# Will this change to a Trainium2 kernel pass its check?

The kernel runs 3 model parts in a row (fnetb, mingru, cerebras) on the 8 cores of one Trainium2 chip. It is written with Tile and Bass and kept as a source tree under src/, which a build step joins into one file. The check builds it, runs it in the instruction-level simulator with the race detector on, and compares the outputs with a reference. The source before the change passes.

## The change

~~~diff
--- a/src/common/exchange.py
+++ b/src/common/exchange.py
@@ -29,16 +29,18 @@
             pool.sem_inc(landed, total if rank else total - sum(engines.values()))
             pool.sem_inc(left, total - engines[rank] if rank else total)
     env.sends += 1
-def broadcast(env, dst, src, **pattern):
+def broadcast(env, pairs, **pattern):
     tc, sent = env.tc, env.nc.gpsimd.remote_dma_broadcast_local_sem_inc
-    with tc.collective(replica_groups=CORES, shared_outs=[dst], sems=2) as cc:
-        landed, left = cc.sems[0], cc.sems[1]
-        inc = cc.remote_dma_broadcast_einops(dst, src, remote_sem=landed, local_sem=left, **pattern)
-        cc.wait_inc(left, sent, acquire_for_writing=[src])
-        cc.wait_inc(landed, inc, acquire=[dst])
-    env.arena.sent(dst, src)
-def gather(env, dst, src):
-    broadcast(env, dst, src, repeat="R p f -> S p R f")
+    with tc.collective(replica_groups=CORES, shared_outs=[dst for dst, _ in pairs], sems=2 * len(pairs)) as cc:
+        for i, (dst, src) in enumerate(pairs):
+            landed, left = cc.sems[2 * i], cc.sems[2 * i + 1]
+            inc = cc.remote_dma_broadcast_einops(dst, src, remote_sem=landed, local_sem=left, **pattern)
+            cc.wait_inc(left, sent, acquire_for_writing=[src])
+            cc.wait_inc(landed, inc, acquire=[dst])
+    for dst, src in pairs:
+        env.arena.sent(dst, src)
+def gather(env, pairs):
+    broadcast(env, pairs, repeat="R p f -> S p R f")
 def swap(env, dst, src):
-    broadcast(env, dst, src, rearrange="R p S f -> S p R f")
+    broadcast(env, [(dst, src)], rearrange="R p S f -> S p R f")
 
--- a/src/common/rows.py
+++ b/src/common/rows.py
@@ -3,12 +3,14 @@
 HALVES = (slice(0, 384), slice(384, 768))
 def own(pid):
     return ((LATE, bass.ds(pid * 112 + 128, 112)), (EARLY, bass.ds(pid * 16, 16)))
-def blocks(hT, kd):
-    view = hT[:].rearrange("p r (k t) -> p k r t", k=kd)
+def blocks(parts):
+    views = [t[:].rearrange("p r (k t) -> p k r t", t=128) for t in parts]
+    per = parts[0].shape[2] // 128
+    view = lambda k: views[k // per][:, k % per]
     return [
-        (128, lambda ap: ap.rearrange("p (r t) -> p r t", r=8), lambda k: view[:, k, :, EARLY]),
-        (448, lambda ap: ap.rearrange("p (r t) -> p r t", r=4), lambda k: view[:, k, 0:4, LATE]),
-        (448, lambda ap: ap.rearrange("p (r t) -> p r t", r=4), lambda k: view[:, k, 4:8, LATE]),
+        (128, lambda ap: ap.rearrange("p (r t) -> p r t", r=8), lambda k: view(k)[:, :, EARLY]),
+        (448, lambda ap: ap.rearrange("p (r t) -> p r t", r=4), lambda k: view(k)[:, 0:4, LATE]),
+        (448, lambda ap: ap.rearrange("p (r t) -> p r t", r=4), lambda k: view(k)[:, 4:8, LATE]),
     ]
 def places(z, b):
     return [z[:, :, b, EARLY], z[:, 0:4, b, LATE], z[:, 4:8, b, LATE]]
--- a/src/mingru/flow.py
+++ b/src/mingru/flow.py
@@ -3,11 +3,12 @@
 from src.common.rows import EARLY
 from src.mingru import gates, load, mlp
 def share(env):
-    exchange.gather(env, env.arena["m.hT"][:], env.arena["f.hT"][:].rearrange("p k t -> p (k t)"))
-    env.stream.rest(env.arena["m.hT"][:])
+    half = env.arena["f.hT"][:].rearrange("p (i k) t -> p i (k t)", i=2)
+    exchange.gather(env, [(env.arena[f"m.hT{i}"][:], half[:, i, :]) for i in range(2)])
+    env.stream.rest(env.arena["m.hT1"][:])
 def scan(env):
     gates.bias(env)
-    gates.gates(env, (0, 1, 2, 3, 4, 5))
+    gates.gates(env)
     flat = [env.arena[n][:].rearrange("p r b t -> p r (b t)") for n in ("m.zall", "m.z")]
     exchange.swap(env, *flat)
     env.stream.rest(flat[0])
--- a/src/mingru/gates.py
+++ b/src/mingru/gates.py
@@ -1,6 +1,6 @@
 from concourse import mybir
 from src.common import pe
-from src.common.pipeline import Banks, Pipeline
+from src.common.pipeline import Pipeline
 from src.common.rows import blocks, places
 from src.mingru.config import KD, NB, P
 ALU = mybir.AluOpType
@@ -44,19 +44,41 @@
         product = lambda: nc.vector.scalar_tensor_tensor(z, shape(self.trail), 0.25, shape(self.side), ALU.mult, ALU.mult)
         self.zed = self.dve(product, self.scanned, self.sided)
         return self.fed
-NAMES = ("hT", "wy", "wf", "wu", "bf", "T", "keep", "feed", "trail", "ty", "side", "last", "z")
-def gates(env, banks):
+NAMES = ("hT0", "hT1", "wy", "wf", "wu", "bf", "T", "keep", "feed", "trail", "ty", "side", "last", "early", "z")
+GROUPS = [(b, w) for b in range(NB) for w in ("wy", "wf", "wu")]
+def gates(env):
     a = env.arena
-    tiles = [a.bank(b, (P, 448)) for b in banks]
-    with Pipeline(env, "gates", [*(a[f"m.{n}"] for n in NAMES), a["k.cols"], a["k.numbers"], *tiles]) as p:
-        ring, before = Banks(p, tiles), [None] * NB
-        for i, (n, shape, rhs) in enumerate(blocks(a["m.hT"], KD)):
-            for b in range(NB):
-                cols = Columns(env, p, i, b, n, shape, before[b])
-                for w, gate in (("wy", cols.side_gate), ("wf", cols.keep_gate), ("wu", cols.scan)):
-                    slot, bank = ring.take()
-                    pairs = [(a[f"m.{w}"][:, k, b * P : (b + 1) * P], rhs(k)) for k in range(KD)]
-                    product = p.step("pe", pe.chain(env, shape(bank[:, 0:n]), pairs))
-                    ring.read_by(slot, gate(bank[:, 0:n], product))
-                before[b] = cols
+    wide = [a.bank(b, (P, 448)) for b in range(6)]
+    narrow = [a.bank(6 + i, (P, 4, 128)) for i in range(2)]
+    (n0, shape0, rhs0), (n1, shape1, rhs1), (_, _, rhs2) = blocks([a["m.hT0"], a["m.hT1"]])
+    with Pipeline(env, "gates", [*(a[f"m.{n}"] for n in NAMES), a["k.cols"], a["k.numbers"], *wide, *narrow]) as p:
+        def product(out, g, rhs, ks, start, stop):
+            b, w = GROUPS[g]
+            pairs = [(a[f"m.{w}"][:, k, b * P : (b + 1) * P], rhs(k)) for k in ks]
+            return pe.chain(env, out, pairs, start=start, stop=stop, skip_group_check=True)
+        first = [narrow[g // 4][:, g % 4, :] for g in range(6)]
+        second = [bank[:] for bank in wide]
+        for part, ks in enumerate((range(0, KD // 2), range(KD // 2, KD))):
+            marks = [p.step("pe", product(shape0(first[g]), g, rhs0, ks, part == 0 and g % 4 == 0, part == 1)) for g in range(6)]
+            marks += [p.step("pe", product(shape1(second[g]), g, rhs1, ks, part == 0, part == 1)) for g in range(6)]
+        early, copies = a["m.early"], []
+        for i, (bank, last) in enumerate(zip(narrow, (marks[3], marks[5]))):
+            n = min(4, 6 - 4 * i)
+            p.wait("act", last)
+            copies.append(p.step("act", env.nc.scalar.copy(early[:, 4 * i : 4 * i + n, :], bank[:, 0:n, :])))
+        taken = [early[:, g, :] for g in range(6)]
+        before = consume(env, p, 0, (n0, shape0), taken, [copies[g // 4] for g in range(6)], [None] * NB)[1]
+        readers, before = consume(env, p, 1, (n1, shape1), second, marks[6:12], before)
+        marks = []
+        for g in range(6):
+            p.wait("pe", readers[g])
+            marks.append(p.step("pe", product(shape1(second[g]), g, rhs2, range(KD), True, True)))
+        consume(env, p, 2, (n1, shape1), second, marks, before)
+def consume(env, p, i, columns, banks, products, before):
+    readers, now = [], []
+    for b in range(NB):
+        now.append(Columns(env, p, i, b, *columns, before[b]))
+        for j, gate in enumerate((now[b].side_gate, now[b].keep_gate, now[b].scan)):
+            readers.append(gate(banks[3 * b + j], products[3 * b + j]))
+    return readers, now
 
--- a/src/mingru/plan.py
+++ b/src/mingru/plan.py
@@ -8,9 +8,10 @@
     *[Buf(f"m.w{n}{c}", (128, KD, FF // CHUNKS), BF16) for n in ("gate", "up") for c in range(CHUNKS)],
     *[Buf(f"m.wdown{c}", (128, PER, D), BF16) for c in range(CHUNKS)],
     Buf("m.bf", (P, NB), F32),
-    Buf("m.hT", (128, 8, D), BF16),
+    *[Buf(f"m.hT{i}", (128, 8, D // 2), BF16) for i in range(2)],
     *[Buf(f"m.{t}", (P, NB, 448), F32) for t in ("T", "keep", "feed", "trail", "ty")],
     Buf("m.side", (P, NB, 448), BF16),
+    Buf("m.early", (P, 6, 128), F32),
     Buf("m.last", (P, NB), F32),
     Buf("m.z", (P, 8, NB, 128), BF16),
     Buf("m.zall", (P, 8, NB, 128), BF16),
~~~

## Review

The change splits m.hT into two tiles, sends them in one collective with four semaphores, and reorders the gate products. The question is where the names m.hT, gather, broadcast, swap, blocks, Banks and f.hT occur in src, so that every reader of a renamed tile is listed.

~~~text
$ grep -rnE 'm\.hT|f\.hT|\.hT|gather\(|broadcast\(|swap\(|blocks|Banks|gates\(|\"hT' src
src/schedule.py:30:    m_load.gates(env)
src/common/rehearse.py:33:    def to_broadcast(self, shape):
src/common/rows.py:6:def blocks(hT, kd):
src/common/wide.py:3:def hidden(env, blocks, product, finish, hidT, ring, flips):
src/common/wide.py:8:    for i in blocks:
src/common/exchange.py:32:def broadcast(env, dst, src, **pattern):
src/common/exchange.py:40:def gather(env, dst, src):
src/common/exchange.py:41:    broadcast(env, dst, src, repeat="R p f -> S p R f")
src/common/exchange.py:42:def swap(env, dst, src):
src/common/exchange.py:43:    broadcast(env, dst, src, rearrange="R p S f -> S p R f")
src/common/pe.py:10:def flip(env, ring, blocks, rows=128):
src/common/pe.py:11:    n = blocks[0].free_size()
src/common/pe.py:12:    bank = ring.take((128, len(blocks), rows), BF16)
src/common/pe.py:13:    for i, b in enumerate(blocks):
src/common/pe.py:33:            env.nc.tensor.matmul(out[:], ident[:], ident[:].unsqueeze(1).to_broadcast([128, 4, 128]), start=True, stop=True)
src/common/pipeline.py:29:class Banks:
src/fnetb/mlp.py:3:from src.common.pipeline import Banks, Pipeline
src/fnetb/mlp.py:21:        ring, marks = Banks(p, tiles), []
src/fnetb/plan.py:25:    Buf("f.hT", (128, KD, 128), BF16),
src/fnetb/norms.py:31:    pe.flip_scaled(env, ring, hn[:], a["f.hT"], "mingru_g_a")
src/mingru/gates.py:3:from src.common.pipeline import Banks, Pipeline
src/mingru/gates.py:4:from src.common.rows import blocks, places
src/mingru/gates.py:47:NAMES = ("hT", "wy", "wf", "wu", "bf", "T", "keep", "feed", "trail", "ty", "side", "last", "z")
src/mingru/gates.py:48:def gates(env, banks):
src/mingru/gates.py:52:        ring, before = Banks(p, tiles), [None] * NB
src/mingru/gates.py:53:        for i, (n, shape, rhs) in enumerate(blocks(a["m.hT"], KD)):
src/mingru/flow.py:6:    exchange.gather(env, env.arena["m.hT"][:], env.arena["f.hT"][:].rearrange("p k t -> p (k t)"))
src/mingru/flow.py:7:    env.stream.rest(env.arena["m.hT"][:])
src/mingru/flow.py:10:    gates.gates(env, (0, 1, 2, 3, 4, 5))
src/mingru/flow.py:12:    exchange.swap(env, *flat)
src/mingru/mlp.py:3:from src.common.pipeline import Banks, Pipeline
src/mingru/mlp.py:31:        ring, marks, gated = Banks(p, tiles), [], None
src/mingru/plan.py:11:    Buf("m.hT", (128, 8, D), BF16),
src/mingru/load.py:2:def gates(env):
src/cerebras/plan.py:13:    Buf("c.hT", (128, KD, NB), BF16),
src/cerebras/attend.py:12:    nc.vector.tensor_copy(twice[:].rearrange("b h u (p w) -> b h (u p) w", w=VRUN), p[:].unsqueeze(3).to_broadcast([NB, NH, 128, VRUN]))
src/cerebras/qkv.py:16:        pe.scaled(env, a["c.hT"][:, k, :], bank[:, k % 6, :], col("cerebras_g_a", k), col("cerebras_b_a", k), "act" if k % 2 else "dve")
src/cerebras/qkv.py:23:        pe.chain(env, flat, [(a["c.hT"][:, k, :], a[f"c.w{n}"][:, k, :]) for k in range(KD)], start=False)
~~~

m.hT is declared at plan.py line 11, is the destination of the gather at flow.py line 6, is passed to stream.rest at line 7, and is used by the gates at gates.py line 53 (and through "hT" in NAMES, line 47). The question is how the original gates.py shapes the products, the scan and the final z write.

~~~text
$ cat -n src/mingru/gates.py | sed -n '1,64p'
1	from concourse import mybir
2	from src.common import pe
3	from src.common.pipeline import Banks, Pipeline
4	from src.common.rows import blocks, places
5	from src.mingru.config import KD, NB, P
6	ALU = mybir.AluOpType
7	ACT = mybir.ActivationFunctionType
8	def bias(env):
9	    env.nc.vector.tensor_scalar(env.arena["m.bf"][:], env.consts.col("mingru_b_f"), 1.5, 0.5, ALU.add, ALU.mult)
10	class Columns:
11	    def __init__(self, env, p, i, b, n, shape, before):
12	        a = env.arena
13	        self.env, self.p, self.i, self.b, self.n, self.shape, self.before = env, p, i, b, n, shape, before
14	        self.T, self.keep, self.feed, self.trail, self.ty, self.side = (a[f"m.{t}"][:, b, 0:n] for t in ("T", "keep", "feed", "trail", "ty", "side"))
15	    def act(self, ins, *marks):
16	        self.p.wait("act", *marks)
17	        return self.p.step("act", ins())
18	    def dve(self, ins, *marks):
19	        self.p.wait("dve", *marks)
20	        return self.p.step("dve", ins())
21	    def gone(self, name):
22	        return getattr(self.before, name) if self.before else None
23	    def side_gate(self, y, product):
24	        nc = self.env.nc
25	        t = self.act(lambda: nc.scalar.activation(self.ty, y, ACT.Tanh, scale=0.5), product, self.gone("sided"))
26	        self.sided = self.dve(lambda: nc.vector.scalar_tensor_tensor(self.side, self.ty, 1.0, y, ALU.add, ALU.mult), t, self.gone("zed"))
27	        return self.sided
28	    def keep_gate(self, f, product):
29	        nc, a, b = self.env.nc, self.env.arena, self.b
30	        t = self.act(lambda: nc.scalar.activation(self.T, f, ACT.Tanh, bias=a["m.bf"][:, b : b + 1], scale=0.5), product, self.gone("fed"))
31	        half = self.env.consts.number[0.5][0:P]
32	        self.kept = self.act(lambda: nc.scalar.activation(self.keep, self.T, ACT.Identity, bias=half, scale=0.5), t, self.gone("scanned"))
33	        self.rest = self.dve(lambda: nc.vector.tensor_scalar(self.T, self.T, -1.0, 1.0, ALU.mult, ALU.add), self.kept)
34	        return t
35	    def scan(self, u, product):
36	        nc, last, b = self.env.nc, self.env.arena["m.last"][:, self.b : self.b + 1], self.b
37	        bias = self.env.consts.col("mingru_b_u", b)
38	        self.fed = self.dve(lambda: nc.vector.scalar_tensor_tensor(self.feed, u, bias, self.T, ALU.add, ALU.mult), product, self.rest, self.gone("scanned"))
39	        first = last if self.before else 0.0
40	        run = lambda: nc.vector.tensor_tensor_scan(self.trail, self.keep, self.feed, first, ALU.mult, ALU.add)
41	        self.scanned = self.dve(run, self.fed, self.kept, self.gone("carried"), self.gone("zed"))
42	        self.carried = self.dve(lambda: nc.vector.tensor_copy(last, self.trail[:, self.n - 1 : self.n]), self.scanned)
43	        z, shape = places(self.env.arena["m.z"], b)[self.i], self.shape
44	        product = lambda: nc.vector.scalar_tensor_tensor(z, shape(self.trail), 0.25, shape(self.side), ALU.mult, ALU.mult)
45	        self.zed = self.dve(product, self.scanned, self.sided)
46	        return self.fed
47	NAMES = ("hT", "wy", "wf", "wu", "bf", "T", "keep", "feed", "trail", "ty", "side", "last", "z")
48	def gates(env, banks):
49	    a = env.arena
50	    tiles = [a.bank(b, (P, 448)) for b in banks]
51	    with Pipeline(env, "gates", [*(a[f"m.{n}"] for n in NAMES), a["k.cols"], a["k.numbers"], *tiles]) as p:
52	        ring, before = Banks(p, tiles), [None] * NB
53	        for i, (n, shape, rhs) in enumerate(blocks(a["m.hT"], KD)):
54	            for b in range(NB):
55	                cols = Columns(env, p, i, b, n, shape, before[b])
56	                for w, gate in (("wy", cols.side_gate), ("wf", cols.keep_gate), ("wu", cols.scan)):
57	                    slot, bank = ring.take()
58	                    pairs = [(a[f"m.{w}"][:, k, b * P : (b + 1) * P], rhs(k)) for k in range(KD)]
59	                    product = p.step("pe", pe.chain(env, shape(bank[:, 0:n]), pairs))
60	                    ring.read_by(slot, gate(bank[:, 0:n], product))
61	                before[b] = cols
~~~

The question here is what Pipeline's step, wait and constructor do, since the new loop no longer goes through Banks.

~~~text
$ cat -n src/common/pipeline.py | sed -n '1,60p'
1	from dataclasses import dataclass
2	@dataclass(frozen=True)
3	class Mark:
4	    who: str
5	    count: int
6	class Pipeline:
7	    def __init__(self, env, name, tensors):
8	        self.env, self.name, self.tensors = env, name, tensors
9	        self.engines = {"pe": env.nc.tensor, "act": env.nc.scalar, "dve": env.nc.vector}
10	        self.sems, self.counts, self.seen, self.done = env.pipeline_sems(), dict.fromkeys(self.engines, 0), {}, {}
11	    def __enter__(self):
12	        self.section = self.env.tc.tile_critical(name=self.name, done=self.done)
13	        self.section.__enter__()
14	        return self
15	    def __exit__(self, *error):
16	        if error[0] is None:
17	            whole = [t[:] for t in self.tensors]
18	            self.done.update({(self.sems[who], n): whole for who, n in self.counts.items() if n})
19	        return self.section.__exit__(*error)
20	    def step(self, who, ins):
21	        ins.then_inc(self.sems[who], 1)
22	        self.counts[who] += 1
23	        return Mark(who, self.counts[who])
24	    def wait(self, who, *marks):
25	        for mark in marks:
26	            if mark is not None and self.seen.get((who, mark.who), 0) < mark.count:
27	                self.engines[who].wait_ge(self.sems[mark.who], mark.count)
28	                self.seen[who, mark.who] = mark.count
29	class Banks:
30	    def __init__(self, pipeline, tiles):
31	        self.pipeline, self.tiles, self.readers, self.turn = pipeline, tiles, [()] * len(tiles), 0
32	    def take(self):
33	        slot = self.turn % len(self.tiles)
34	        self.turn += 1
35	        self.pipeline.wait("pe", *self.readers[slot])
36	        return slot, self.tiles[slot]
37	    def read_by(self, slot, *marks):
38	        self.readers[slot] = marks
~~~

Original gates.py takes each bank from a six-slot ring and waits for its last reader before reuse; Pipeline orders only by marks and hands its tensor list to the section. The products go through pe.chain. The question is whether chain accepts start, stop and skip_group_check, and which flags reach each matmul.

~~~text
$ cat -n src/common/pe.py | sed -n '1,50p'
1	from concourse import mybir
2	from src.common.arena import BF16
3	ACT = mybir.ActivationFunctionType
4	ALU = mybir.AluOpType
5	def chain(env, out, pairs, start=True, stop=True, **kw):
6	    pairs = list(pairs)
7	    for i, (lhsT, rhs) in enumerate(pairs):
8	        last = env.nc.tensor.matmul(out, lhsT, rhs, start=start and i == 0, stop=stop and i == len(pairs) - 1, **kw)
9	    return last
10	def flip(env, ring, blocks, rows=128):
11	    n = blocks[0].free_size()
12	    bank = ring.take((128, len(blocks), rows), BF16)
13	    for i, b in enumerate(blocks):
14	        env.nc.tensor.transpose(bank[0:n, i, :], b, env.consts.ident[0:rows, 0:rows])
15	    return bank
16	def scaled(env, out, in_, scale, bias=None, on="act"):
17	    nc = env.nc
18	    if on == "act":
19	        return nc.scalar.activation(out, in_, ACT.Identity, bias=0.0 if bias is None else bias, scale=scale)
20	    if bias is None:
21	        return nc.vector.tensor_scalar_mul(out, in_, scale)
22	    return nc.vector.tensor_scalar(out, in_, scale, bias, ALU.mult, ALU.add)
23	def flip_scaled(env, ring, x, out, gain, bias=None, rows=None):
24	    rows, col = rows or x.shape[0], env.consts.col
25	    bank = flip(env, ring, [x[:, k : k + 128] for k in range(0, x.free_size(), 128)], x.shape[0])
26	    for k in range(bank.shape[1]):
27	        scaled(env, out[:, k, :], bank[:, k, 0:rows], col(gain, k), col(bias, k) if bias else None, "act" if k % 2 else "dve")
28	def keep_warm(env, bank, us):
29	    n = int(us * 0.7 / 0.22)
30	    if n > 0:
31	        out, ident = env.arena.bank(bank, (128, 4, 128)), env.consts.ident
32	        for _ in range(n):
33	            env.nc.tensor.matmul(out[:], ident[:], ident[:].unsqueeze(1).to_broadcast([128, 4, 128]), start=True, stop=True)
~~~

The grep showed the call m_load.gates(env) at schedule.py line 30. The question is the whole order of calls, which places the sends and the banks in time.

~~~text
$ cat -n src/schedule.py | sed -n '1,60p'
1	from src.cerebras import attend, flow as cerebras, keys, load as c_load
2	from src.common import exchange, pe
3	from src.common.arena import Ring
4	from src.common.fill import Fill, Wait
5	from src.common.rows import EARLY, LATE
6	from src.fnetb import flow as fnetb, load as f_load
7	from src.mingru import flow as mingru, load as m_load
8	CHAIN, KEYS = (0, 1, 2, 3), (6, 7)
9	class Rows:
10	    def __init__(self, env, i, own):
11	        self.env, self.own, self.out, self.rows = env, env.arena[own], env.outs[i], env.arena[f"o.rows{i}"]
12	    def prepare(self):
13	        self.env.nc.vector.memset(self.rows[:], 0.0)
14	    def collect(self):
15	        exchange.to_first(self.env, self.rows[:], self.own[:])
16	    def store(self):
17	        for here, first, p in ((EARLY, 0, 16), (LATE, 128, 112)):
18	            there = self.out[first : first + 8 * p, :].rearrange("(r p) d -> p r d", p=p)
19	            self.env.stream.store(there[:, 0, :], self.own[here, :])
20	            self.env.stream.store(there[:, 1:8, :], self.rows[here, 1:8, :])
21	def run(env):
22	    with env.tc.manual_schedule():
23	        stages(env)
24	def stages(env):
25	    a = env.arena
26	    env.fill = fill = Fill(lambda us: pe.keep_warm(env, 5, us))
27	    ring = Ring(a, KEYS)
28	    f_load.inputs(env)
29	    f_load.weights(env)
30	    m_load.gates(env)
31	    env.warm(8)
32	    m_load.out(env)
33	    m_load.mlp(env, 0, ("gate",))
34	    fnetb.run(env)
35	    mingru.share(env)
36	    env.warm(8)
37	    for h in range(3):
38	        c_load.keys(env, h)
39	        fill.add(keys.flip(env, h, ring))
40	    mingru.scan(env)
41	    fill(9)
42	    env.warm(5)
43	    mingru.rest(env, lambda: (attend.clear_mask(env), c_load.qkv(env)))
44	    fill(13)
45	    cerebras.chain(env, CHAIN, [Rows(env, 0, "f.y"), Rows(env, 1, "m.y")])
46	    for name in ("f.y", "m.y", "o.rows0", "o.rows1"):
47	        a.touch(name)
~~~

The schedule adds keys.flip for three heads on a ring of banks 6 and 7 between mingru.share and mingru.scan, the banks that the change now takes in the gates. The question is how Fill, in src/common/fill.py, runs or holds these jobs.

~~~text
$ grep -rnE . src/common/fill.py
1:from dataclasses import dataclass
2:@dataclass(frozen=True)
3:class Wait:
4:    us: float
5:class Fill:
6:    def __init__(self, idle):
7:        self.clock, self.queue, self.idle = 0.0, [], idle
8:    def add(self, *stages, at=0.0):
9:        self.queue.append([at, list(stages)])
10:    def run(self, stage):
11:        for us in stage:
12:            self.busy(us)
13:    def busy(self, us):
14:        self.clock += us
15:    def piece(self, entry):
16:        try:
17:            us = next(entry[1][0])
18:        except StopIteration:
19:            entry[1].pop(0)
20:            if not entry[1]:
21:                self.queue.remove(entry)
22:            return
23:        if isinstance(us, Wait):
24:            entry[0] = self.clock + us.us
25:        else:
26:            self.clock += us
27:    def __call__(self, us):
28:        end = self.clock + us
29:        while self.clock < end:
30:            ready = [e for e in self.queue if e[0] <= self.clock]
31:            if ready:
32:                self.piece(ready[0])
33:            else:
34:                until = min([end, *(e[0] for e in self.queue)])
35:                self.idle(until - self.clock)
36:                self.clock = until
37:    def drain(self):
38:        while self.queue:
39:            self(1.0)
~~~

fill.add only queues the flips, which run from fill(9) after scan. The change starts one accumulation flag per narrow bank (g modulo 4 equal to 0) and leaves the flag off for the other groups. The question is what the docs and the library say of the start flag and of skip_group_check.

~~~text
$ grep -rnE 'skip_group_check|start=|pending.zero|zero region|accumulation group' docs
(library or docs, not printed)
~~~

The docs (02-psum.md) say that start=True clears the has_written bits of the whole bank on the 32-partition quadrants that the matmul writes, which fits one start per narrow bank. The change asks a collective for four semaphores and runs two broadcasts in it. The question is where the library defines collective, its sems, wait_inc and its broadcast, and what it limits.

~~~text
$ grep -rnE 'def collective|shared_outs|def wait_inc|acquire_for_writing|def remote_dma_broadcast_einops|remote_dma_broadcast_local_sem_inc' lib/concourse
(library or docs, not printed)
~~~

The grep pointed, among other places, to lib/concourse/tile.py lines 629 to 678. The question is where the library bounds sems in a collective, or refuses waits, for one with four slots.

~~~text
$ grep -rnE 'COLLECTIVE_SEM|collective_sem|num_collective|ring slots|sems: int|ring of|sems=' lib/concourse/tile.py
(library or docs, not printed)
~~~

The grep in tile.py pointed to line 1478, where the collective ring defaults to 8 slots, and to lines 2110 to 2151, where slots are taken. The question is whether a gather with 4 slots and a swap with 2 can meet slots still in use.

~~~text
$ cat -n lib/concourse/tile.py | sed -n '2105,2165p'
(library or docs, not printed)
~~~

The ring continues from where the last taking ended, so 4 and 2 slots of 8 stay apart. The Pipeline enters tile_critical with a done map. The question is how the docs page on Tile describes the section's entry waits and its done map.

~~~text
$ grep -rnE tile_critical docs/trainium-docs/programming-models/02-tile.md
(library or docs, not printed)
~~~

Lines 118 to 140 of 02-tile.md describe the critical section; what does it wait for on entry and exit?

~~~text
$ cat -n docs/trainium-docs/programming-models/02-tile.md | sed -n '116,165p'
(library or docs, not printed)
~~~

Lines 118 to 164 of 02-tile.md showed that with a done map Tile makes body instructions wait for earlier work on their tensors and, at the section's edges, orders aliases (tensors that alloc_sbuf_tensor_at placed on shared bytes under different names), while order inside stays with the kernel. Do the marks, banks and slots, taken together, let the changed kernel pass?

## Verdict

1. The change splits m.hT into two broadcasts and accumulates twelve products in two k halves, in banks 0 to 7, before the gates read.
2. Bank reuse: Banks.take (pipeline.py 32 to 36) guarded it. Now the third block waits on readers[g] of block 1, the last reader in each gate (gates.py 23 to 46). The narrow banks take both k halves of the first block and are not reused by a later block.
3. Banks 6 and 7 also serve keys.flip, but fill.add only queues it (fill.py 8 and 9), and fill(9) follows scan (schedule.py 39 to 41).
4. Accumulation flags weigh most. start=True clears the whole bank's bits on the quadrants written (02-psum.md). It comes first in each narrow bank, at g 0 and 4 of part 0 only; later groups use disjoint columns and overwrite, and part 1 adds.
5. m.early: ACT copies after marks[3] and marks[5], and the gates wait for the copies. The section's edges order aliases.
6. Every wait names an increment issued earlier in program order, so no cycle inside the section.
7. Slots: 4 plus 2 of a ring of 8, each with one send.
8. Open: the packing total was not computed (m.early adds 3072 bytes), and the encoding rules for the strided half source were not read. Both are likely harmless.

Forecast: passes.

## The check

~~~text
tile_stack_fnetb_mingru_cerebras.py: 36 modules, 1253 lines
Relative error of output 0 in the simulator: 2.734e-03
Relative error of output 1 in the simulator: 5.129e-03
Relative error of output 2 in the simulator: 6.326e-03
1 passed
~~~

## What the pass rests on

The changed kernel passed, with relative errors of 2.734e-03, 5.129e-03 and 6.326e-03, so the check showed no fault of flags, banks or slots. The flag rule for the narrow banks weighed most. Does the comparison notice if every group of part 0 starts with start=True?

In gates.py the condition g % 4 == 0 lets only the first group in each narrow bank carry start=True, which clears the has_written bits of the whole bank on the quadrants written. With the condition removed, groups 1, 2, 3 and 5 clear the bits of the groups before them in their bank after their part 0 sums are written. In part 1 the first matmuls of groups 0, 1, 2 and 4 find clear bits and overwrite, so their first k half is lost. The products already pass skip_group_check=True, so the kernel should likely end with wrong values and not with an error of the group check.

~~~diff
--- a/src/mingru/gates.py
+++ b/src/mingru/gates.py
@@ -59,7 +59,7 @@
         first = [narrow[g // 4][:, g % 4, :] for g in range(6)]
         second = [bank[:] for bank in wide]
         for part, ks in enumerate((range(0, KD // 2), range(KD // 2, KD))):
-            marks = [p.step("pe", product(shape0(first[g]), g, rhs0, ks, part == 0 and g % 4 == 0, part == 1)) for g in range(6)]
+            marks = [p.step("pe", product(shape0(first[g]), g, rhs0, ks, part == 0, part == 1)) for g in range(6)]
             marks += [p.step("pe", product(shape1(second[g]), g, rhs1, ks, part == 0, part == 1)) for g in range(6)]
         early, copies = a["m.early"], []
         for i, (bank, last) in enumerate(zip(narrow, (marks[3], marks[5]))):
~~~

Wrong values: the build and the race detector raise nothing, output 0 likely keeps its error of 2.734e-03, and output 1 fails the comparison because groups 0, 1, 2 and 4 lose their first k half.

~~~text
tile_stack_fnetb_mingru_cerebras.py: 36 modules, 1253 lines
Relative error of output 0 in the simulator: 2.734e-03
Relative error of output 1 in the simulator: 1.390e-01
Relative error of output 2 in the simulator: 4.158e-01
E   AssertionError: relative error 1.389825e-01 > 2e-2 in output 1
E   assert 0.13898251047269564 < 0.02
1 failed
~~~

## Why

In src/mingru/gates.py six groups share banks 6 and 7, each summed in two k halves with other groups' matmuls between. By 02-psum.md, start=True clears the has_written bits, not the data, of the whole bank on the quadrants written; a start=False matmul overwrites where bits are clear. The passing version starts only groups 0 and 4, in part 0. With start=True on all six there, output 1 rose from 5.129e-03 to 1.390e-01 and failed, while output 0 kept 2.734e-03. The runs do not isolate the readers[g] waits, m.early, the collective's slots or the packing. In the gates before the change and in the version that passed, no start=True fell in a bank between another group's first and last matmul there; in the failing one it did.

Read before the verdict: src/mingru/gates.py:1-64, src/common/pipeline.py:1-60, src/common/pe.py:1-50, src/schedule.py:1-60, lib/concourse/tile.py:2105-2165, docs/trainium-docs/programming-models/02-tile.md:116-165.
